# Will this change to a Trainium2 kernel pass its check?

The kernel runs 3 model parts in a row (loftr, wavlm, wan) on the 8 cores of one Trainium2 chip. It is written with Tile and Bass and kept as a source tree under src/, which a build step joins into one file. The check builds it, runs it in the instruction-level simulator with the race detector on, and compares the outputs with a reference. The source before the change passes.

## The change

~~~diff
--- a/src/schedule.py
+++ b/src/schedule.py
@@ -39,39 +39,38 @@
     with s.block(h, "stream_loftr_o", gate=l["l_got"]):
         loftr_front.later_loads(s, l, ins, ("o", "mup"))
     loftr.queries(h, k, l)
-    with h.section("small_wavlm", [s.late]):
-        wavlm_loads.small_loads(h, s.late, nc.scalar, k, w, ins)
     loftr.prefix(h, k, l)
     exchange.scatter(tc, (l["l_pab"][:, :], l["l_pre"][:, :]), pattern=exchange.ROWS)
     loftr.inside(h, k, l)
     wan.mem_columns(h, k, n)
-    with h.section("small_wan", [s.late]):
-        wan_loads.vector_rows(h, s.late, nc.scalar, k["rows2"], ins)
-    with s.block(h, "stream_wavlm", gate=l["l_pab"]):
+    with s.block(h, "stream_wavlm", gate=l["l_pab"], small=s.late):
         loftr_front.later_loads(s, l, ins, ("mdown",))
+        wavlm_loads.bias_loads(s.late, nc.sync, w, ins)
         wavlm_loads.loads(s, w, ins, ("k", "v", "q"))
+        wavlm_loads.small_loads(h, s.late, nc.sync, k, w, ins)
+        wan_loads.vector_rows(h, s.late, nc.sync, k["rows2"], ins)
         wan_loads.slot_columns(h, s, n, ins)
     loftr.closing(h, k, l, n)
     with s.block(h, "stream_wavlm_o"):
         wavlm_loads.loads(s, w, ins, ("o",))
-    wavlm.vector_table(h, k, w)
-    wan.cond(h, k, n)
     wavlm.project(h, s, k, w, l["l_y"], l["l_y"][:, :, 0:NA])
     exchange.gather(tc, (flat(w["w_kg"]), flat3(w["w_ks"])), (w["w_vg"][:, :, :], w["w_vs"][:, :]))
     loftr.rows_out(h, k, l)
-    wan.keep_warm(h, k, 14)
+    wavlm.vector_table(h, k, w)
+    wan.keep_warm(h, k, 10)
     exchange.quiet_gather(
         tc, n["n_kv2g"][:, :, :, :, :].rearrange("p t a r c -> p (t a) r c"), flat(n["n_kvs2"], "p t a c -> p (t a) c"),
         "R p j c -> S p j R c", w["w_vg"][:, :, :])
-    wavlm.attention(h, s, k, w, l["l_y"], l["l_y"][:, :, 0:NA])
+    wavlm.attention(h, k, w, l["l_y"], l["l_y"][:, :, 0:NA])
     with s.block(h, "stream_mod", gate=w["w_vg"], small=s.late):
         wavlm_loads.ffn_loads(s, w, ins)
         wan_loads.mod_columns(s, n, ins, 0)
         wan_loads.mod_columns(s, n, ins, 1)
         wan_loads.late_small(h, s.late, nc.sync, n, ins)
     exchange.gather(tc, *((flat(w[f"w_xg{c}"]), flat3(w[f"w_nb{c}"])) for c in range(2)))
+    wan.cond(h, k, n)
     wan.modulation(h, k, n)
-    wan.cross_keys(h, k, n)
+    wan.rope_tables(h, k, n)
     exchange.gather(tc, (n["n_modg"][:, :].rearrange("p (r c) -> p r c", r=8), n["n_msend"][:, :]), stream="mod")
     exchange.quiet_gather(tc, y0_all[:, :, :], l["l_ynat"][:, :], "R p f -> S R p f", w["w_xg1"][:, :, :, :])
     with s.block(h, "stream_slots", gate=w["w_xg1"]):
@@ -79,44 +78,47 @@
     wavlm.feed_forward(h, k, w)
     exchange.scatter(tc, *((flat(w[f"w_parts{c}"]), flat(w[f"w_part{c}"])) for c in range(2)))
     wan.spread(h, k, n)
-    wan.fold(h, n, range(0, 6))
+    wan.fold(h, n, range(0, 3))
     wan.keep_warm(h, k, 8)
     with s.block(h, "stream_o", gate=w["w_parts1"]):
-        wan_loads.square(s, n, ins, "o", range(0, 2))
+        wan_loads.square(s, n, ins, "cq", range(3, 4))
     wavlm.finish(h, k, w)
     wan.input_norm(h, k, n, w)
     exchange.gather(tc, (flat(n["n_ng"]), flat3(n["n_wn"])))
-    wan.rope_tables(h, k, n)
+    wan.fold(h, n, range(3, 6))
+    wan.keep_warm(h, k, 12)
     with s.block(h, "stream_cq", gate=n["n_ng"]):
-        wan_loads.square(s, n, ins, "cq", range(3, 4))
-        wan_loads.square(s, n, ins, "o", range(2, 3))
-    wan.keep_warm(h, k, 8)
+        wan_loads.square(s, n, ins, "o", range(0, 2))
     wan.queries_keys(h, k, n)
     exchange.gather(tc, (n["n_sg"][:, :], n["n_srow"][:, :]), pattern="R p f -> S (R p) f")
     wan.values_rope(h, k, n)
     wan.keep_warm(h, k, 6, bank=5)
     with s.block(h, "stream_co", gate=n["n_sg"]):
-        wan_loads.square(s, n, ins, "o", range(3, 4))
-        wan_loads.square(s, n, ins, "co", range(0, 2))
+        wan_loads.square(s, n, ins, "o", range(2, 4))
+        wan_loads.square(s, n, ins, "co", range(0, 3))
     wan.self_attention(h, k, n)
     exchange.scatter(tc, (flat(n["n_recv"]), flat(n["n_send"])))
-    wan.keep_warm(h, k, 10)
+    wan.normal_keys(h, k, n)
+    wan.turn_keys(h, k, n)
+    wan.keep_warm(h, k, 3)
     wan.zeros(h, n)
     wavlm.rows_out(h, k, w)
     with s.block(h, "stream_last", gate=n["n_recv"]):
-        wan_loads.square(s, n, ins, "co", range(2, 4))
+        wan_loads.square(s, n, ins, "co", range(3, 4))
     wan.token_stages(h, k, n, w)
     with s.block(h, "stream_ffn"):
         wan_loads.feed_forward(s, n, ins)
     exchange.gather(tc, *((flat(n[f"n_hg{c}"]), flat3(n[f"n_h3{c}"])) for c in range(4)))
     exchange.quiet_gather(tc, y1_all[:, :, :], w["w_ynat"][:, :], "R p f -> S R p f", n["n_hg3"][:, :, :, :])
+    y0 = outs[0]
+    gate = nc.sync.keepalive_nop([nc.sync.lower_ap(n["n_hg3"][:, :, :, :])])
+    with tc.issue_after(gate.ins):
+        nc.sync.dma_start(out=y0[0:512, :].rearrange("(r p) f -> r p f", p=NA), in_=y0_all[:, 0:NA, :])
+        nc.sync.dma_start(out=y0[512:640, :].rearrange("(r p) f -> r p f", p=NB), in_=y0_all[:, NA:, :])
+        nc.sync.dma_start(out=outs[1][:, :].rearrange("(r p) f -> r p f", p=NA), in_=y1_all[:, :, :])
     wan.keep_warm(h, k, 10)
     wan.feed_forward(h, k, n)
     exchange.scatter(tc, *((flat(n[f"n_parts{c}"]), flat(n[f"n_part{c}"])) for c in range(4)))
-    y0 = outs[0]
-    nc.scalar.dma_start(out=y0[0:512, :].rearrange("(r p) f -> r p f", p=NA), in_=y0_all[:, 0:NA, :])
-    nc.scalar.dma_start(out=y0[512:640, :].rearrange("(r p) f -> r p f", p=NB), in_=y0_all[:, NA:, :])
-    nc.scalar.dma_start(out=outs[1][:, :].rearrange("(r p) f -> r p f", p=NA), in_=y1_all[:, :, :])
     wan.finish(h, k, n)
     exchange.gather(tc, (n["n_yall"][:, :, :], n["n_ynat"][:, :]))
     for half in range(2):
--- a/src/wan/crosskv.py
+++ b/src/wan/crosskv.py
@@ -34,29 +34,26 @@
         lane, copy = (act, nc.scalar.copy) if tt else (dve, nc.vector.tensor_copy)
         lane.wait(h.pe, counts[tt])
         lane.holds(t["n_kvs2"], at=lane.up(copy(t["n_kvs2"][:, tt, :, :], bank[:, 0:384].rearrange("p (a c) -> p a c", a=2))))
-def keys(h, k, t, banks):
+def _rows(t, tt):
+    return t["n_kv2g"][:, tt, 0, :, :].rearrange("p r c -> p (r c)")
+def normal_keys(h, k, t):
+    nc, act, dve = h.nc, h.act, h.dve
+    vecs = k["vecs2"]
+    nc.vector.tensor_tensor(t["n_gg"][:, :], vecs[:, G_CQ : G_CQ + 12], vecs[:, G_CK : G_CK + 12], ALU.mult)
+    for tt in range(2):
+        act.then(nc.scalar.activation(t["n_junk"][:, :], _rows(t, tt), ACT.Square, accum_out=t["n_r2"][:, tt : tt + 1]))
+    dve.wait(act, norms.rsqrt(h, t["n_r2"][:, :], t["n_r2"][:, :], 1.0 / D, EPS))
+    for tt in range(2):
+        ins = nc.vector.tensor_scalar(_rows(t, tt), _rows(t, tt), t["n_r2"][:, tt : tt + 1], None, ALU.mult)
+    dve.up(ins)
+def turn_keys(h, k, t, banks):
     nc, pe, act, dve = h.nc, h.pe, h.act, h.dve
-    vecs = k["vecs2"]
-    dve.up(nc.vector.tensor_tensor(t["n_gg"][:, :], vecs[:, G_CQ : G_CQ + 12], vecs[:, G_CK : G_CK + 12], ALU.mult))
-    gains = dve.n
-    for tt in range(2):
-        src = t["n_kv2g"][:, tt, 0, :, :].rearrange("p r c -> p (r c)")
-        act.then(nc.scalar.activation(t["n_junk"][:, :], src, ACT.Square, accum_out=t["n_r2"][:, tt : tt + 1]))
-    scale = norms.rsqrt(h, t["n_r2"][:, :], t["n_r2"][:, :], 1.0 / D, EPS)
-    dve.wait(act, scale)
-    for tt in range(2):
-        src = t["n_kv2g"][:, tt, 0, :, :].rearrange("p r c -> p (r c)")
-        ins = nc.vector.tensor_scalar(src, src, t["n_r2"][:, tt : tt + 1], None, ALU.mult)
-    pe.wait(dve, dve.up(ins))
-    act.wait(dve, gains)
-    free = {}
-    for b in range(3):
-        bank = banks[b]
+    for b, bank in enumerate(banks):
         view = bank[:, :].bitcast(BF16)
         for i in range(4):
             head = b * 4 + i
             for tt in range(2):
-                src = t["n_kv2g"][:, tt, 0, :, :].rearrange("p r c -> p (r c)")[:, head * 128 : head * 128 + 128]
+                src = _rows(t, tt)[:, head * 128 : head * 128 + 128]
                 ins = nc.tensor.transpose(view[:, i * 256 + tt * 128 : i * 256 + tt * 128 + 128], src, k["ident"][:, :])
         turned = pe.up(ins)
         lane = act if b % 2 else dve
--- a/src/wan/layer.py
+++ b/src/wan/layer.py
@@ -26,12 +26,17 @@
         h.pe.holds(*_names(t, "mem", "memT"), k["ident"], *h.bank[0:3])
         h.act.holds(t["n_memT"], h.bank[1])
         h.dve.holds(t["n_memT"], h.bank[0], h.bank[2])
-def cross_keys(h, k, t):
-    with h.section("wan_keys"):
-        crosskv.keys(h, k, t, h.bank[0:3])
+def normal_keys(h, k, t):
+    with h.section("wan_normal_keys"):
+        crosskv.normal_keys(h, k, t)
+        h.act.holds(*_names(t, "kv2g", "junk", "r2"))
+        h.dve.holds(*_names(t, "kv2g", "gg", "r2"), k["vecs2"])
+def turn_keys(h, k, t):
+    with h.section("wan_turn_keys"):
+        crosskv.turn_keys(h, k, t, h.bank[0:3])
         h.pe.holds(t["n_kv2g"], k["ident"], *h.bank[0:3])
-        h.act.holds(*_names(t, "kv2g", "junk", "r2", "gg", "k2T"), *h.bank[0:3])
-        h.dve.holds(*_names(t, "kv2g", "gg", "r2", "k2T"), k["vecs2"], *h.bank[0:3])
+        h.act.holds(*_names(t, "gg", "k2T"), h.bank[1])
+        h.dve.holds(*_names(t, "gg", "k2T"), h.bank[0], h.bank[2])
 def spread(h, k, t):
     with h.section("wan_spread"):
         mod.slot_bias(h, k, t, h.bank[5], mod.spread(h, t))
--- a/src/wan/plan.py
+++ b/src/wan/plan.py
@@ -14,7 +14,7 @@
     ("n_wf", [128, 6, 6, 128], BF16, "WF", 0),
     ("n_mem", [128, 2, 1536], BF16, "W2", 36864),
     ("n_memT", [128, 12, 256], BF16, "W2", 27648),
-    ("n_junk", [128, 1536], BF16, "W1", 66048),
+    ("n_junk", [128, 1536], BF16, "AC", 33472),
     ("n_junk32", [128, 2, 3, 128], F32, "W2", 30720),
     ("n_kvs2", [128, 2, 2, 192], BF16, "AC", 31232),
     ("n_kv2g", [128, 2, 2, 8, 192], BF16, "WM", 0),
--- a/src/wavlm/attend.py
+++ b/src/wavlm/attend.py
@@ -2,14 +2,15 @@
 from src.common import attend
 from src.wavlm.config import N
 BF16 = mybir.dt.bfloat16
-def window_attention(h, s, k, t):
+def window_attention(h, k, t):
     nc, pe, act, dve = h.nc, h.pe, h.act, h.dve
     first = (h.me(nc.tensor) // 4) * 4
-    window = h.me(nc.sync) // 4
+    mine = h.me(nc.gpsimd) // 4
     vg = t["w_vg"][:, :, :].rearrange("p (w a b) f -> p w a b f", w=2, a=2)
     for b in range(2):
-        s.v.up(nc.sync.dma_start(out=t["w_vn"][b * 64 : b * 64 + 64, :, :], in_=vg[:, window, :, b, :]), 16)
-    s.v.holds(t["w_vn"], t["w_vg"])
+        ins = nc.gpsimd.tensor_copy(t["w_vn"][b * 64 : b * 64 + 64, :, :], vg[:, mine, :, b, :])
+    values = h.pool.up(ins)
+    h.pool.holds(t["w_vn"], t["w_vg"], at=values)
     def score(pair, out):
         nc.tensor.matmul(out, lhsT=k["flip"][:, :], rhs=t["w_pos"][:, pair, :], start=True, stop=False, skip_group_check=True)
         return nc.tensor.matmul(
@@ -19,7 +20,7 @@
     done = attend.weights(
         h, k, score=score, banks=h.bank[0:3], p=t["w_p"], pT=t["w_pT"], neg=t["w_neg"], total=t["w_sum"], turn_banks=h.bank[3:5],
     )
-    pe.wait(s.v, s.v.n)
+    pe.wait(h.pool, values)
     for part in range(2):
         bank = h.bank[part]
         pe.wait(*done[part])
--- a/src/wavlm/layer.py
+++ b/src/wavlm/layer.py
@@ -21,10 +21,10 @@
         h.nc.gpsimd.memset(k["rows2"][:, :], 0.0)
         h.pool.up(h.nc.gpsimd.memset(t["w_qbd"][:, :, :, :], 0.0))
         h.pool.holds(t["w_qbd"], k["rows2"])
-def attention(h, s, k, t, src, view):
-    with h.section("wavlm_attend", [s.v]):
+def attention(h, k, t, src, view):
+    with h.section("wavlm_attend"):
         used = [*h.bank[0:5], *h.bank[6:8]]
-        attend.window_attention(h, s, k, t)
+        attend.window_attention(h, k, t)
         close.project(h, k, t, view)
         h.table(GELU)
         h.pe.holds(*_names(t, "kg", "qbd", "pos", "p", "vn", "pT", "mixT", "wo", "bias", "x1b", "sq"), *used)
--- a/src/wavlm/qkv.py
+++ b/src/wavlm/qkv.py
@@ -9,13 +9,15 @@
 def ffn_loads(s, t, ins):
     for name in ("up", "down"):
         s.halves(("w", name), t["w_w" + name], ins["wavlm_w_" + name], parts=1)
+def bias_loads(lane, engine, t, ins):
+    for i, b in enumerate(("b_q", "b_k", "b_v", "b_o", "b_down")):
+        if b != "b_v":
+            lane.up(engine.dma_start(out=t["w_bias"][:, i, :], in_=ins["wavlm_" + b].rearrange("(n p) -> n p", p=128)), 16)
+    lane.up(engine.dma_start(out=t["w_bv"][0:1, :], in_=ins["wavlm_b_v"].unsqueeze(0)), 16)
+    lane.holds(t["w_bias"], t["w_bv"])
 def small_loads(h, lane, engine, k, t, ins):
     def up(dst, src):
         lane.up(engine.dma_start(out=dst, in_=src), 16)
-    for i, b in enumerate(("b_q", "b_k", "b_v", "b_o", "b_down")):
-        if b != "b_v":
-            up(t["w_bias"][:, i, :], ins["wavlm_" + b].rearrange("(n p) -> n p", p=128))
-    up(t["w_bv"][0:1, :], ins["wavlm_b_v"].unsqueeze(0))
     me = h.me(engine)
     pos = ins["wavlm_pos_bias"]
     for hh in range(2):
@@ -24,7 +26,7 @@
     for name, row in (("g_a", 0), ("b_a", 6), ("g_m", 12), ("b_m", 18), ("b_up", 24)):
         vec = ins["wavlm_" + name].rearrange("(n p) -> n p", p=128)
         up(k["rows2"][row : row + vec.shape[0], :], vec)
-    lane.holds(t["w_bias"], t["w_pos"], t["w_bv"], k["rows2"])
+    lane.holds(t["w_pos"], k["rows2"])
 def project(h, s, k, t, x):
     nc, pe, act, dve = h.nc, h.pe, h.act, h.dve
     def product(bank, name, row):
~~~

## Review

The first question is what order src/schedule.py issues before the change and where lanes such as s.late are created.

~~~text
$ cat -n src/schedule.py | sed -n '1,80p'
1	from src.common import consts, exchange
2	from src.common.arena import Arena, BF16
3	from src.common.lanes import Hands, Lane
4	from src.common.stream import Stream
5	from src.loftr import front as loftr_front
6	from src.loftr import layer as loftr
7	from src.loftr import plan as loftr_plan
8	from src.loftr.config import NA, NB
9	from src.wan import layer as wan
10	from src.wan import loads as wan_loads
11	from src.wan import plan as wan_plan
12	from src.wavlm import layer as wavlm
13	from src.wavlm import plan as wavlm_plan
14	from src.wavlm import qkv as wavlm_loads
15	def flat(t, pattern="p a b c -> p a (b c)"):
16	    return t[:, :, :, :].rearrange(pattern)
17	def flat3(t):
18	    return t[:, :, :].rearrange("p a b -> p (a b)")
19	def run(tc, ins, outs):
20	    nc = tc.nc
21	    arena = Arena(nc)
22	    h = Hands(tc)
23	    s = Stream(tc)
24	    s.small, s.rows, s.late, s.v = (Lane(tc, None, n) for n in ("small", "rows", "late", "v"))
25	    k = arena.plan(consts.ROWS)
26	    l, w, n = arena.plan(loftr_plan.ROWS), arena.plan(wavlm_plan.ROWS), arena.plan(wan_plan.ROWS)
27	    ins = {name: v[:] for name, v in ins.items()}
28	    ins["table"] = nc.inline_tensor(consts.table_data(), name="table_in")[:, :]
29	    ins["percore"] = nc.inline_tensor(consts.per_core_data().reshape(8 * 128, consts.PER_CORE), name="percore_in")[:, :]
30	    y0_all = nc.dram_tensor("y0_all", [8, 80, 768], BF16)
31	    y1_all = nc.dram_tensor("y1_all", [8, 64, 768], BF16)
32	    loftr.opening(h, s, k, l, ins)
33	    with s.block(h, "stream_loftr", small=s.late):
34	        wan_loads.mem_rows(s, n, ins)
35	        wan_loads.cross_columns(s, n, ins)
36	        wan_loads.bias_rows(s.late, nc.sync, n, ins)
37	    wavlm.zeros(h, k, w)
38	    exchange.scatter(tc, (l["l_got"][:, :], l["l_send"][:, :]), pattern=exchange.ROWS)
39	    with s.block(h, "stream_loftr_o", gate=l["l_got"]):
40	        loftr_front.later_loads(s, l, ins, ("o", "mup"))
41	    loftr.queries(h, k, l)
42	    with h.section("small_wavlm", [s.late]):
43	        wavlm_loads.small_loads(h, s.late, nc.scalar, k, w, ins)
44	    loftr.prefix(h, k, l)
45	    exchange.scatter(tc, (l["l_pab"][:, :], l["l_pre"][:, :]), pattern=exchange.ROWS)
46	    loftr.inside(h, k, l)
47	    wan.mem_columns(h, k, n)
48	    with h.section("small_wan", [s.late]):
49	        wan_loads.vector_rows(h, s.late, nc.scalar, k["rows2"], ins)
50	    with s.block(h, "stream_wavlm", gate=l["l_pab"]):
51	        loftr_front.later_loads(s, l, ins, ("mdown",))
52	        wavlm_loads.loads(s, w, ins, ("k", "v", "q"))
53	        wan_loads.slot_columns(h, s, n, ins)
54	    loftr.closing(h, k, l, n)
55	    with s.block(h, "stream_wavlm_o"):
56	        wavlm_loads.loads(s, w, ins, ("o",))
57	    wavlm.vector_table(h, k, w)
58	    wan.cond(h, k, n)
59	    wavlm.project(h, s, k, w, l["l_y"], l["l_y"][:, :, 0:NA])
60	    exchange.gather(tc, (flat(w["w_kg"]), flat3(w["w_ks"])), (w["w_vg"][:, :, :], w["w_vs"][:, :]))
61	    loftr.rows_out(h, k, l)
62	    wan.keep_warm(h, k, 14)
63	    exchange.quiet_gather(
64	        tc, n["n_kv2g"][:, :, :, :, :].rearrange("p t a r c -> p (t a) r c"), flat(n["n_kvs2"], "p t a c -> p (t a) c"),
65	        "R p j c -> S p j R c", w["w_vg"][:, :, :])
66	    wavlm.attention(h, s, k, w, l["l_y"], l["l_y"][:, :, 0:NA])
67	    with s.block(h, "stream_mod", gate=w["w_vg"], small=s.late):
68	        wavlm_loads.ffn_loads(s, w, ins)
69	        wan_loads.mod_columns(s, n, ins, 0)
70	        wan_loads.mod_columns(s, n, ins, 1)
71	        wan_loads.late_small(h, s.late, nc.sync, n, ins)
72	    exchange.gather(tc, *((flat(w[f"w_xg{c}"]), flat3(w[f"w_nb{c}"])) for c in range(2)))
73	    wan.modulation(h, k, n)
74	    wan.cross_keys(h, k, n)
75	    exchange.gather(tc, (n["n_modg"][:, :].rearrange("p (r c) -> p r c", r=8), n["n_msend"][:, :]), stream="mod")
76	    exchange.quiet_gather(tc, y0_all[:, :, :], l["l_ynat"][:, :], "R p f -> S R p f", w["w_xg1"][:, :, :, :])
77	    with s.block(h, "stream_slots", gate=w["w_xg1"]):
78	        wan_loads.square(s, n, ins, "cq", range(0, 3))
79	    wavlm.feed_forward(h, k, w)
80	    exchange.scatter(tc, *((flat(w[f"w_parts{c}"]), flat(w[f"w_part{c}"])) for c in range(2)))
~~~

The question here is how lanes count, wait and hold tiles, and what a section does with them at its end.

~~~text
$ cat -n src/common/lanes.py | sed -n '1,49p'
1	from contextlib import contextmanager
2	LN_EXP, GELU = "natural_log_exp_and_others", "gelu_apprx_tanh_and_others"
3	class Lane:
4	    def __init__(self, tc, engine, name):
5	        self.e, self.sem, self.n, self.held = engine, tc.alloc_semaphore(name), 0, []
6	    def up(self, ins, by=1):
7	        ins.then_inc(self.sem, by)
8	        self.n += by
9	        return self.n
10	    def then(self, ins):
11	        self.wait(self, self.up(ins))
12	        return self.n
13	    def wait(self, lane, count):
14	        if count:
15	            self.e.wait_ge(lane.sem, count)
16	    def holds(self, *tensors, at=None):
17	        self.held.append((at, [t[:] for t in tensors]))
18	class Hands:
19	    def __init__(self, tc):
20	        self.tc, self.nc = tc, tc.nc
21	        nc = tc.nc
22	        self.pe, self.act, self.dve, self.pool = (
23	            Lane(tc, e, n) for e, n in ((nc.tensor, "pe"), (nc.scalar, "act"), (nc.vector, "dve"), (nc.gpsimd, "pool"))
24	        )
25	        self.sp = Lane(tc, nc.sync, "sp")
26	        self.lanes = [self.pe, self.act, self.dve, self.pool, self.sp]
27	        self._me = {}
28	        self.bank = [nc.alloc_psum_tensor(f"bank{i}", [128, 512]) for i in range(8)]
29	    def me(self, engine):
30	        key = str(engine.engine)
31	        if key not in self._me:
32	            self._me[key] = engine.partition_id()
33	        return self._me[key]
34	    def table(self, name):
35	        self.nc.scalar.preload_act_table_set(name)
36	    @contextmanager
37	    def section(self, name, extra=()):
38	        done = {}
39	        lanes = [*self.lanes, *extra]
40	        for lane in lanes:
41	            lane.n, lane.held = 0, []
42	        with self.tc.tile_critical(name=name, done=done):
43	            yield
44	            for lane in lanes:
45	                assert lane.n or not lane.held, f"{name}: {lane.sem} holds tensors but never counts"
46	                if lane.n:
47	                    done[(lane.sem, lane.n)] = []
48	                for at, tensors in lane.held:
49	                    done.setdefault((lane.sem, at or lane.n), []).extend(tensors)
~~~

The question here is where n_junk, n_kv2g, n_kvs2 and their neighbours in region AC are placed.

~~~text
$ cat -n src/wan/plan.py | sed -n '1,72p'
1	from src.common.arena import BF16, F32
2	ROWS = [
3	    ("n_wmod", [128, 12, 1152], BF16, "W1", 36864),
4	    *((f"n_wo{q}", [128, 3, 1536], BF16, "W1", 9216 * q) for q in range(4)),
5	    *((f"n_wcq{q}", [128, 3, 1536], BF16, "W1", 36864 + 9216 * q) for q in range(4)),
6	    *((f"n_wco{q}", [128, 3, 1536], BF16, "W2", 9216 * q) for q in range(4)),
7	    ("n_wup", [128, 12, 560], BF16, "W1", 0),
8	    ("n_wdown", [112, 5, 1536], BF16, "W1", 13440),
9	    *((f"n_hg{c}", [128, 8, 3, 64], BF16, "W1", 36864 + 3072 * c) for c in range(4)),
10	    *((f"n_part{c}", [128, 8, 3, 64], BF16, "W1", 49152 + 3072 * c) for c in range(4)),
11	    *((f"n_parts{c}", [128, 8, 3, 64], BF16, "W1", 61440 + 3072 * c) for c in range(4)),
12	    ("n_raw", [128, 12, 3, 256], BF16, "W1", 0),
13	    ("n_wckv", [128, 12, 384], BF16, "WM", 18432),
14	    ("n_wf", [128, 6, 6, 128], BF16, "WF", 0),
15	    ("n_mem", [128, 2, 1536], BF16, "W2", 36864),
16	    ("n_memT", [128, 12, 256], BF16, "W2", 27648),
17	    ("n_junk", [128, 1536], BF16, "W1", 66048),
18	    ("n_junk32", [128, 2, 3, 128], F32, "W2", 30720),
19	    ("n_kvs2", [128, 2, 2, 192], BF16, "AC", 31232),
20	    ("n_kv2g", [128, 2, 2, 8, 192], BF16, "WM", 0),
21	    ("n_k2T", [128, 12, 256], BF16, "WM", 12288),
22	    ("n_modg", [128, 72], F32, "CK", 15456),
23	    ("n_mods", [128, 72], F32, "CK", 15744),
24	    ("n_sc", [128, 12], BF16, "CK", 16032),
25	    ("n_mod0", [128, 12], BF16, "CK", 16064),
26	    ("n_bslot", [128, 8], F32, "CK", 16096),
27	    ("n_btmp", [128, 6], F32, "CK", 16320),
28	    ("n_msend", [128, 9], F32, "CK", 16160),
29	    ("n_gg", [128, 12], F32, "CK", 16224),
30	    ("n_r2", [128, 2], F32, "CK", 16288),
31	    ("n_bias", [12, 4, 128], BF16, "CK", 7264),
32	    ("n_bckv", [1, 384], BF16, "CK", 5152),
33	    ("n_wn", [128, 6, 64], BF16, "AC", 29888),
34	    ("n_ng", [128, 8, 6, 64], BF16, "W2", 18432),
35	    ("n_csn", [128, 12, 64], BF16, "W1", 64512),
36	    ("n_dup", [128, 12, 128], BF16, "W2", 24576),
37	    ("n_cs", [128, 2, 768], BF16, "WM", 24576),
38	    ("n_kq", [128, 1792], BF16, "AC", 0),
39	    ("n_rot", [128, 1792], BF16, "AC", 3584),
40	    ("n_sqr", [128, 2, 512], BF16, "AC", 7168),
41	    ("n_t1", [128, 2, 512], BF16, "AC", 9216),
42	    ("n_t2", [128, 2, 512], BF16, "AC", 33472),
43	    ("n_rk", [128, 512], F32, "AC", 11264),
44	    ("n_p", [128, 3, 512], BF16, "AC", 13312),
45	    ("n_v", [128, 4, 256], BF16, "AC", 16384),
46	    ("n_pT", [128, 4, 768], BF16, "WM", 18432),
47	    ("n_srow", [1, 1024], BF16, "AC", 25280),
48	    ("n_sg", [8, 1024], BF16, "AC", 31424),
49	    ("n_neg", [128, 6], F32, "AC", 23296),
50	    ("n_tot", [128, 6], F32, "AC", 23328),
51	    ("n_rq", [128, 6], F32, "AC", 23360),
52	    ("n_send", [128, 8, 2, 64], BF16, "AC", 18432),
53	    ("n_recv", [128, 8, 2, 64], BF16, "AC", 20480),
54	    ("n_mixB", [128, 4, 64], BF16, "AC", 22784),
55	    ("n_x2", [128, 12, 64], F32, "W2", 36864),
56	    ("n_x2b", [128, 12, 64], BF16, "W2", 39936),
57	    ("n_x3", [128, 12, 64], F32, "W2", 41472),
58	    ("n_x3b", [128, 12, 64], BF16, "W2", 44544),
59	    ("n_q2p", [128, 6, 4, 64], BF16, "AC", 0),
60	    ("n_p2", [128, 6, 256], BF16, "AC", 3072),
61	    ("n_pT2", [128, 12, 128], BF16, "AC", 6144),
62	    ("n_cmix", [128, 12, 64], BF16, "AC", 9216),
63	    ("n_c", [128, 12, 64], F32, "AC", 10752),
64	    ("n_sq", [128, 12, 64], BF16, "AC", 13824),
65	    ("n_n", [128, 12, 64], BF16, "AC", 15360),
66	    *((f"n_h3{c}", [128, 3, 64], BF16, "AC", 16896 + 384 * c) for c in range(4)),
67	    ("n_rs", [128, 64], F32, "AC", 22528),
68	    ("n_hid", [112, 5, 512], BF16, "WM", 18432),
69	    ("n_y", [128, 12, 64], BF16, "AC", 0),
70	    ("n_ynat", [128, 768], BF16, "AC", 3072),
71	    ("n_yall", [128, 8, 768], BF16, "WM", 0),
72	]
~~~

The files answered: schedule order, lanes zeroed per section, and n_junk at AC 33472 after the change, where line 42 places n_t2. Hazards named: n_junk over AC neighbours; s.late mixed into stream_wavlm; moved rope tables and cq 3 loads; pool partition copies. What is the rest of the schedule?

~~~text
$ cat -n src/schedule.py | sed -n '76,124p'
76	    exchange.quiet_gather(tc, y0_all[:, :, :], l["l_ynat"][:, :], "R p f -> S R p f", w["w_xg1"][:, :, :, :])
77	    with s.block(h, "stream_slots", gate=w["w_xg1"]):
78	        wan_loads.square(s, n, ins, "cq", range(0, 3))
79	    wavlm.feed_forward(h, k, w)
80	    exchange.scatter(tc, *((flat(w[f"w_parts{c}"]), flat(w[f"w_part{c}"])) for c in range(2)))
81	    wan.spread(h, k, n)
82	    wan.fold(h, n, range(0, 6))
83	    wan.keep_warm(h, k, 8)
84	    with s.block(h, "stream_o", gate=w["w_parts1"]):
85	        wan_loads.square(s, n, ins, "o", range(0, 2))
86	    wavlm.finish(h, k, w)
87	    wan.input_norm(h, k, n, w)
88	    exchange.gather(tc, (flat(n["n_ng"]), flat3(n["n_wn"])))
89	    wan.rope_tables(h, k, n)
90	    with s.block(h, "stream_cq", gate=n["n_ng"]):
91	        wan_loads.square(s, n, ins, "cq", range(3, 4))
92	        wan_loads.square(s, n, ins, "o", range(2, 3))
93	    wan.keep_warm(h, k, 8)
94	    wan.queries_keys(h, k, n)
95	    exchange.gather(tc, (n["n_sg"][:, :], n["n_srow"][:, :]), pattern="R p f -> S (R p) f")
96	    wan.values_rope(h, k, n)
97	    wan.keep_warm(h, k, 6, bank=5)
98	    with s.block(h, "stream_co", gate=n["n_sg"]):
99	        wan_loads.square(s, n, ins, "o", range(3, 4))
100	        wan_loads.square(s, n, ins, "co", range(0, 2))
101	    wan.self_attention(h, k, n)
102	    exchange.scatter(tc, (flat(n["n_recv"]), flat(n["n_send"])))
103	    wan.keep_warm(h, k, 10)
104	    wan.zeros(h, n)
105	    wavlm.rows_out(h, k, w)
106	    with s.block(h, "stream_last", gate=n["n_recv"]):
107	        wan_loads.square(s, n, ins, "co", range(2, 4))
108	    wan.token_stages(h, k, n, w)
109	    with s.block(h, "stream_ffn"):
110	        wan_loads.feed_forward(s, n, ins)
111	    exchange.gather(tc, *((flat(n[f"n_hg{c}"]), flat3(n[f"n_h3{c}"])) for c in range(4)))
112	    exchange.quiet_gather(tc, y1_all[:, :, :], w["w_ynat"][:, :], "R p f -> S R p f", n["n_hg3"][:, :, :, :])
113	    wan.keep_warm(h, k, 10)
114	    wan.feed_forward(h, k, n)
115	    exchange.scatter(tc, *((flat(n[f"n_parts{c}"]), flat(n[f"n_part{c}"])) for c in range(4)))
116	    y0 = outs[0]
117	    nc.scalar.dma_start(out=y0[0:512, :].rearrange("(r p) f -> r p f", p=NA), in_=y0_all[:, 0:NA, :])
118	    nc.scalar.dma_start(out=y0[512:640, :].rearrange("(r p) f -> r p f", p=NB), in_=y0_all[:, NA:, :])
119	    nc.scalar.dma_start(out=outs[1][:, :].rearrange("(r p) f -> r p f", p=NA), in_=y1_all[:, :, :])
120	    wan.finish(h, k, n)
121	    exchange.gather(tc, (n["n_yall"][:, :, :], n["n_ynat"][:, :]))
122	    for half in range(2):
123	        dst = outs[2][:, half * 768 : half * 768 + 768].rearrange("(r p) f -> p r f", p=NA)
124	        (nc.sync, nc.scalar)[half].dma_start(out=dst, in_=n["n_yall"][half * 64 : half * 64 + 64, :, :])
~~~

Lines 76 to 124 gave the rest: n_wco2 is loaded in stream_last before the change and in stream_co after it, and the three output copies move from nc.scalar to nc.sync behind a nop on n_hg3. Which pages describe issue_after, keepalive_nop and tile_critical?

~~~text
$ grep -rnE 'issue_after|keepalive_nop|def tile_critical|wait_inc' docs
(library or docs, not printed)
~~~

The grep pointed to docs/trainium-docs/programming-models/02-tile.md, lines 120 to 177, 328, 329 and 556, for critical sections, the dropped wait and queue placement. How does a section with a done map wait at entry, and what does it publish to later users of its tiles?

~~~text
$ cat -n docs/trainium-docs/programming-models/02-tile.md | sed -n '108,180p'
(library or docs, not printed)
~~~

Who lists the tiles that the moved sections of src/wan/layer.py touch?

~~~text
$ cat -n src/wan/layer.py | sed -n '1,75p'
1	from src.common import ffn
2	from src.common.lanes import GELU, LN_EXP
3	from src.common.warm import warm
4	from src.wan import close, crosskv, mod, qkv, rope, selfatt, tokens
5	from src.wan.config import B_UP, KA, KB, KT, QA, QB, UP_ROWS, UP_TILES
6	def _names(t, *ns):
7	    return [t["n_" + n] for n in ns]
8	def cond(h, k, t):
9	    with h.section("wan_cond"):
10	        mod.silu(h, k, t)
11	        h.table(LN_EXP)
12	        h.act.holds(t["n_mods"], k["vecs2"])
13	        h.dve.holds(*_names(t, "sc", "mods"), k["vecs2"])
14	def modulation(h, k, t):
15	    with h.section("wan_mod"):
16	        mod.columns(h, k, t, h.bank[7])
17	        h.pe.holds(*_names(t, "wmod", "sc"), h.bank[7])
18	        h.dve.holds(t["n_msend"], k["vecs2"], h.bank[7])
19	def keep_warm(h, k, count, bank=7):
20	    with h.section("warm"):
21	        warm(h, k, h.bank[bank], count)
22	        h.pe.holds(k["ident"], h.bank[bank])
23	def mem_columns(h, k, t):
24	    with h.section("wan_mem"):
25	        crosskv.turn_mem(h, k, t, h.bank[0:3])
26	        h.pe.holds(*_names(t, "mem", "memT"), k["ident"], *h.bank[0:3])
27	        h.act.holds(t["n_memT"], h.bank[1])
28	        h.dve.holds(t["n_memT"], h.bank[0], h.bank[2])
29	def cross_keys(h, k, t):
30	    with h.section("wan_keys"):
31	        crosskv.keys(h, k, t, h.bank[0:3])
32	        h.pe.holds(t["n_kv2g"], k["ident"], *h.bank[0:3])
33	        h.act.holds(*_names(t, "kv2g", "junk", "r2", "gg", "k2T"), *h.bank[0:3])
34	        h.dve.holds(*_names(t, "kv2g", "gg", "r2", "k2T"), k["vecs2"], *h.bank[0:3])
35	def spread(h, k, t):
36	    with h.section("wan_spread"):
37	        mod.slot_bias(h, k, t, h.bank[5], mod.spread(h, t))
38	        h.pe.holds(*_names(t, "raw", "mod0"), h.bank[5])
39	        h.dve.holds(*_names(t, "mod0", "modg", "mods", "bslot", "btmp"), k["vecs2"], k["percore"], h.bank[5])
40	def fold(h, t, rows):
41	    with h.section("wan_fold"):
42	        mod.fold(h, t, rows)
43	        h.act.holds(*_names(t, "raw", "mods", "junk32"))
44	        h.dve.holds(*_names(t, "raw", "mods", "wf", "junk32"))
45	def rope_tables(h, k, t):
46	    with h.section("wan_tables"):
47	        rope.tables(h, k, t, h.bank[4:6])
48	        h.pe.holds(t["n_dup"], k["ident"], *h.bank[4:6])
49	        h.act.holds(t["n_cs"], h.bank[5])
50	        h.dve.holds(*_names(t, "csn", "dup", "cs"), h.bank[4])
51	def input_norm(h, k, t, w):
52	    with h.section("wan_input"):
53	        close.input_norm(h, k, t, w, lambda i: None)
54	        h.pe.holds(w["w_y"], w["w_sq"], k["ones"], *h.bank[6:8])
55	        h.act.holds(w["w_c"], w["w_sq"], w["w_rs"], h.bank[7])
56	        h.dve.holds(w["w_y"], w["w_c"], w["w_rs"], t["n_wn"], *h.bank[6:8])
57	def queries_keys(h, k, t):
58	    with h.section("wan_qk"):
59	        qkv.project(h, k, t)
60	        h.pe.holds(*_names(t, "ng", "wf", "sqr"), k["cols"], *h.bank[0:6])
61	        h.act.holds(*_names(t, "sqr", "bslot"), *h.bank[0:6])
62	        h.dve.holds(*_names(t, "kq", "bslot"), k["vecs2"], *h.bank[0:6])
63	def values_rope(h, k, t):
64	    with h.section("wan_rope"):
65	        done = []
66	        for i, slot in enumerate((KA, KB, QA, QB)):
67	            done.append(rope.rotate(
68	                h, k, t, at=qkv.AT[slot], n=qkv.WIDTH[slot], bank=h.bank[i], buffer=i % 2, free=done[i - 2] if i > 1 else 0,
69	                table=512 if slot == QB else 0))
70	        qkv.values(h, t)
71	        h.pe.holds(*_names(t, "ng", "wf", "kq"), k["swap"], *h.bank[0:4], *h.bank[6:8])
72	        h.act.holds(t["n_v"], *h.bank[6:8])
73	        h.pool.holds(*_names(t, "kq", "cs", "t1"))
74	        h.dve.holds(*_names(t, "v", "cs", "t1", "t2", "rot"), *h.bank[0:4], *h.bank[6:8])
75	def self_attention(h, k, t):
~~~

How do keys, rsqrt results and the bank transposes order themselves in the body of src/wan/crosskv.py, and is the dictionary free used after its removal?

~~~text
$ cat -n src/wan/crosskv.py | sed -n '1,71p'
1	import math
2	from concourse import mybir
3	from src.common import norms
4	from src.wan.config import D, EPS, G_CK, G_CQ
5	ALU, ACT = mybir.AluOpType, mybir.ActivationFunctionType
6	BF16 = mybir.dt.bfloat16
7	def turn_mem(h, k, t, banks):
8	    nc, pe, act, dve = h.nc, h.pe, h.act, h.dve
9	    for b, bank in enumerate(banks):
10	        view = bank[:, :].bitcast(BF16)
11	        for i in range(4):
12	            for tt in range(2):
13	                at = i * 256 + tt * 128
14	                src = t["n_mem"][:, tt, (b * 4 + i) * 128 : (b * 4 + i) * 128 + 128]
15	                ins = nc.tensor.transpose(view[:, at : at + 128], src, k["ident"][:, :])
16	        turned = pe.up(ins)
17	        lane, copy = (act, nc.scalar.copy) if b % 2 else (dve, nc.vector.tensor_copy)
18	        lane.wait(pe, turned)
19	        have = lane.up(copy(t["n_memT"][:, b * 4 : b * 4 + 4, :], view.rearrange("p (k r) -> p k r", r=256)))
20	        pe.wait(lane, have)
21	def project(h, k, t, banks):
22	    nc, pe = h.nc, h.pe
23	    counts = []
24	    for tt, bank in enumerate(banks):
25	        out = bank[:, 0:384]
26	        nc.tensor.matmul(out, lhsT=k["ones"][0:1, :], rhs=t["n_bckv"][0:1, :], start=True, stop=False)
27	        for kk in range(12):
28	            ins = nc.tensor.matmul(out, lhsT=t["n_memT"][:, kk, tt * 128 : tt * 128 + 128], rhs=t["n_wckv"][:, kk, :], start=False, stop=kk == 11)
29	        counts.append(pe.up(ins))
30	    return counts
31	def store(h, t, banks, counts):
32	    nc, act, dve = h.nc, h.act, h.dve
33	    for tt, bank in enumerate(banks):
34	        lane, copy = (act, nc.scalar.copy) if tt else (dve, nc.vector.tensor_copy)
35	        lane.wait(h.pe, counts[tt])
36	        lane.holds(t["n_kvs2"], at=lane.up(copy(t["n_kvs2"][:, tt, :, :], bank[:, 0:384].rearrange("p (a c) -> p a c", a=2))))
37	def keys(h, k, t, banks):
38	    nc, pe, act, dve = h.nc, h.pe, h.act, h.dve
39	    vecs = k["vecs2"]
40	    dve.up(nc.vector.tensor_tensor(t["n_gg"][:, :], vecs[:, G_CQ : G_CQ + 12], vecs[:, G_CK : G_CK + 12], ALU.mult))
41	    gains = dve.n
42	    for tt in range(2):
43	        src = t["n_kv2g"][:, tt, 0, :, :].rearrange("p r c -> p (r c)")
44	        act.then(nc.scalar.activation(t["n_junk"][:, :], src, ACT.Square, accum_out=t["n_r2"][:, tt : tt + 1]))
45	    scale = norms.rsqrt(h, t["n_r2"][:, :], t["n_r2"][:, :], 1.0 / D, EPS)
46	    dve.wait(act, scale)
47	    for tt in range(2):
48	        src = t["n_kv2g"][:, tt, 0, :, :].rearrange("p r c -> p (r c)")
49	        ins = nc.vector.tensor_scalar(src, src, t["n_r2"][:, tt : tt + 1], None, ALU.mult)
50	    pe.wait(dve, dve.up(ins))
51	    act.wait(dve, gains)
52	    free = {}
53	    for b in range(3):
54	        bank = banks[b]
55	        view = bank[:, :].bitcast(BF16)
56	        for i in range(4):
57	            head = b * 4 + i
58	            for tt in range(2):
59	                src = t["n_kv2g"][:, tt, 0, :, :].rearrange("p r c -> p (r c)")[:, head * 128 : head * 128 + 128]
60	                ins = nc.tensor.transpose(view[:, i * 256 + tt * 128 : i * 256 + tt * 128 + 128], src, k["ident"][:, :])
61	        turned = pe.up(ins)
62	        lane = act if b % 2 else dve
63	        lane.wait(pe, turned)
64	        for i in range(4):
65	            head = b * 4 + i
66	            out, src, g = t["n_k2T"][:, head, :], view[:, i * 256 : i * 256 + 256], t["n_gg"][:, head : head + 1]
67	            if lane is act:
68	                ins = nc.scalar.activation(out, src, ACT.Copy, scale=g)
69	            else:
70	                ins = nc.vector.tensor_scalar(out, src, g, None, ALU.mult)
71	        lane.up(ins)
~~~

src/wan/layer.py gave the holds; free in the old keys body is assigned at line 52 and does not recur there. Which w_ tiles share bytes with the moved n_junk?

~~~text
$ cat -n src/wavlm/plan.py | sed -n '1,38p'
1	from src.common.arena import BF16, F32
2	ROWS = [
3	    ("w_wk", [128, 6, 768], BF16, "W2", 0),
4	    ("w_wv", [128, 6, 768], BF16, "W2", 9216),
5	    ("w_wq", [128, 6, 768], BF16, "W2", 18432),
6	    ("w_wo", [128, 6, 768], BF16, "W2", 27648),
7	    ("w_wup", [128, 6, 384], BF16, "W2", 36864),
8	    ("w_wdown", [128, 3, 768], BF16, "W2", 41472),
9	    ("w_bias", [6, 5, 128], BF16, "CK", 10336),
10	    ("w_bv", [1, 768], BF16, "CK", 11616),
11	    ("w_mixT", [128, 6, 64], BF16, "CK", 13152),
12	    ("w_vs", [64, 768], BF16, "CK", 13920),
13	    ("w_pos", [128, 6, 256], BF16, "WF", 0),
14	    ("w_qbd", [128, 6, 2, 64], BF16, "WF", 3072),
15	    ("w_vn", [128, 2, 768], BF16, "WF", 4608),
16	    ("w_vg", [64, 8, 768], BF16, "AC", 0),
17	    ("w_kg", [128, 8, 6, 64], BF16, "AC", 12288),
18	    ("w_ks", [128, 6, 64], BF16, "AC", 18432),
19	    ("w_neg", [128, 6], F32, "AC", 19200),
20	    ("w_sum", [128, 6], F32, "AC", 19232),
21	    ("w_x1", [128, 6, 64], F32, "AC", 19456),
22	    ("w_x1b", [128, 6, 64], BF16, "AC", 20992),
23	    ("w_rs", [128, 64], F32, "AC", 21760),
24	    ("w_sq", [128, 6, 64], BF16, "AC", 22016),
25	    ("w_p", [128, 6, 256], BF16, "AC", 25280),
26	    ("w_pT", [128, 12, 128], BF16, "AC", 28352),
27	    ("w_c", [128, 6, 64], F32, "AC", 31424),
28	    ("w_n", [128, 6, 64], F32, "AC", 32960),
29	    *((f"w_nb{c}", [128, 3, 64], BF16, "AC", 34496 + 384 * c) for c in range(2)),
30	    ("w_hid", [128, 3, 512], BF16, "AC", 35264),
31	    *((f"w_xg{c}", [128, 8, 3, 64], BF16, "W2", 3072 * c) for c in range(2)),
32	    *((f"w_part{c}", [128, 8, 3, 64], BF16, "W2", 6144 + 3072 * c) for c in range(2)),
33	    *((f"w_parts{c}", [128, 8, 3, 64], BF16, "W2", 12288 + 3072 * c) for c in range(2)),
34	    ("w_x2", [128, 6, 64], F32, "AC", 25280),
35	    ("w_x2b", [128, 6, 64], BF16, "AC", 26816),
36	    ("w_y", [128, 6, 64], BF16, "AC", 27584),
37	    ("w_ynat", [64, 768], BF16, "AC", 28352),
38	]
~~~

In the window attention, which lanes write and read w_vn?

~~~text
$ cat -n src/wavlm/attend.py | sed -n '1,38p'
1	from concourse import bass, mybir
2	from src.common import attend
3	from src.wavlm.config import N
4	BF16 = mybir.dt.bfloat16
5	def window_attention(h, s, k, t):
6	    nc, pe, act, dve = h.nc, h.pe, h.act, h.dve
7	    first = (h.me(nc.tensor) // 4) * 4
8	    window = h.me(nc.sync) // 4
9	    vg = t["w_vg"][:, :, :].rearrange("p (w a b) f -> p w a b f", w=2, a=2)
10	    for b in range(2):
11	        s.v.up(nc.sync.dma_start(out=t["w_vn"][b * 64 : b * 64 + 64, :, :], in_=vg[:, window, :, b, :]), 16)
12	    s.v.holds(t["w_vn"], t["w_vg"])
13	    def score(pair, out):
14	        nc.tensor.matmul(out, lhsT=k["flip"][:, :], rhs=t["w_pos"][:, pair, :], start=True, stop=False, skip_group_check=True)
15	        return nc.tensor.matmul(
16	            out, lhsT=t["w_qbd"][:, pair, :, :], rhs=t["w_kg"][:, bass.ds(first, 4), pair, :], start=False, stop=True,
17	            skip_group_check=True,
18	        )
19	    done = attend.weights(
20	        h, k, score=score, banks=h.bank[0:3], p=t["w_p"], pT=t["w_pT"], neg=t["w_neg"], total=t["w_sum"], turn_banks=h.bank[3:5],
21	    )
22	    pe.wait(s.v, s.v.n)
23	    for part in range(2):
24	        bank = h.bank[part]
25	        pe.wait(*done[part])
26	        for i in range(3):
27	            pair = part * 3 + i
28	            for rt in range(2):
29	                ins = nc.tensor.matmul(
30	                    bank[:, i * 128 : (i + 1) * 128], lhsT=t["w_vn"][:, rt, pair * 128 : (pair + 1) * 128],
31	                    rhs=t["w_pT"][:, pair * 2 + rt, :], start=rt == 0, stop=rt == 1,
32	                )
33	        mixed = pe.up(ins)
34	        for half, (lane, copy) in enumerate(((act, nc.scalar.copy), (dve, nc.vector.tensor_copy))):
35	            rows = slice(half * 64, half * 64 + 64)
36	            lane.wait(pe, mixed)
37	            src = bank[rows, 0:384].rearrange("p (k n) -> p k n", n=128)[:, :, half * 64 : half * 64 + 64]
38	            lane.up(copy(t["w_mixT"][rows, part * 3 : part * 3 + 3, :], src))
~~~

The attention body waits for the values before its second product. Which waits order w_bias, w_bv and the ring marks in the project body of src/wavlm/qkv.py?

~~~text
$ cat -n src/wavlm/qkv.py | sed -n '1,46p'
1	from concourse import bass, mybir
2	from src.common import matmul
3	from src.common.stream import weight_view
4	from src.wavlm.config import KT, N
5	ALU, ACT = mybir.AluOpType, mybir.ActivationFunctionType
6	def loads(s, t, ins, names):
7	    for name in names:
8	        s.halves(("w", name), t["w_w" + name], ins["wavlm_w_" + name], parts=1)
9	def ffn_loads(s, t, ins):
10	    for name in ("up", "down"):
11	        s.halves(("w", name), t["w_w" + name], ins["wavlm_w_" + name], parts=1)
12	def small_loads(h, lane, engine, k, t, ins):
13	    def up(dst, src):
14	        lane.up(engine.dma_start(out=dst, in_=src), 16)
15	    for i, b in enumerate(("b_q", "b_k", "b_v", "b_o", "b_down")):
16	        if b != "b_v":
17	            up(t["w_bias"][:, i, :], ins["wavlm_" + b].rearrange("(n p) -> n p", p=128))
18	    up(t["w_bv"][0:1, :], ins["wavlm_b_v"].unsqueeze(0))
19	    me = h.me(engine)
20	    pos = ins["wavlm_pos_bias"]
21	    for hh in range(2):
22	        src = bass.AP(pos.tensor, 448 - (me % 4) * 64 + hh * 1023, [[1, 64], [2046, 6], [1, 256]])
23	        up(t["w_pos"][hh * 64 : hh * 64 + 64, :, :], src)
24	    for name, row in (("g_a", 0), ("b_a", 6), ("g_m", 12), ("b_m", 18), ("b_up", 24)):
25	        vec = ins["wavlm_" + name].rearrange("(n p) -> n p", p=128)
26	        up(k["rows2"][row : row + vec.shape[0], :], vec)
27	    lane.holds(t["w_bias"], t["w_pos"], t["w_bv"], k["rows2"])
28	def project(h, s, k, t, x):
29	    nc, pe, act, dve = h.nc, h.pe, h.act, h.dve
30	    def product(bank, name, row):
31	        matmul.bias_cols(nc, bank[:, 0:384], t["w_bias"][:, row, :], k["pick64"], 6, N)
32	        done = pe.up(matmul.weight_cols(nc, bank, t["w_" + name], x, range(KT), 6, N))
33	        return done, bank[:, 0:384].rearrange("p (k n) -> p k n", n=N)
34	    done, view = product(h.bank[2], "wk", 1)
35	    act.wait(pe, done)
36	    act.holds(t["w_ks"], at=act.up(nc.scalar.copy(t["w_ks"][:, :, :], view)))
37	    done = pe.up(matmul.token_rows(nc, h.bank[3:5], x, t["w_wv"], t["w_bv"], k["ones"], KT, N, 384))
38	    dve.wait(pe, done)
39	    for part in range(2):
40	        ins = nc.vector.tensor_copy(t["w_vs"][:, part * 384 : part * 384 + 384], h.bank[3 + part][0:N, 0:384])
41	    dve.holds(t["w_vs"], at=dve.up(ins))
42	    done, view = product(h.bank[5], "wq", 0)
43	    act.wait(pe, done)
44	    act.up(nc.scalar.activation(t["w_qbd"][0:64, :, 0, :], view[0:64], ACT.Copy, scale=0.125))
45	    dve.wait(pe, done)
46	    dve.up(nc.vector.tensor_scalar(t["w_qbd"][64:128, :, 1, :], view[64:128], 0.125, None, ALU.mult))
~~~

src/wavlm/qkv.py reads w_bias and w_bv without a ring mark. The shift of b equal 1 in the gpsimd copy is open. Does the library refuse a Pool instruction whose input and output start at different partitions?

~~~text
$ grep -rnE '(Pool|POOL|GpSimd|gpsimd).{0,80}(start partition|partition start|same partition|different partition|cross.partition|partition shift|start_partition)|(start partition|partition start|same partition|different partition|start_partition).{0,80}(Pool|POOL|GpSimd|gpsimd)' lib/concourse
(nothing)
~~~

The last grep printed no line, so no refusal of a Pool copy across partitions was found in lib/concourse by that pattern, and the simulator's handling of it stays open. The remaining question for the run is whether the moved loads, tiles and copies keep every order that the lines read support.

## Verdict

1. The change moves small loads to nc.sync, w_vn copies to gpsimd, and splits or moves cond, keys, tables, folds, cq 3, co 2 and output copies.
2. n_junk: AC 33472 + 1536*2 = 36544. It overlaps w_n, w_nb, w_hid and n_t2, which are used in other sections; n_sg ends at 31424 + 2048 = 33472.
3. n_wco2 (W2 18432 to 27648) covers n_ng and n_dup. pe lists n_ng in wan_qk and wan_rope, traced before stream_co.
4. n_wcq3 (W1 64512) follows rope_tables, which lists n_csn on dve. n_cs (WM 24576 to 27648) is above n_pT, which ends at 24576.
5. n_wo0 and n_wo1 overlie n_raw; fold 3 to 5 precedes them and lists raw on act and dve.
6. Keys: act squares, rsqrt and dve scaling wait inside normal_keys; turn_keys gets n_kv2g and n_gg through the listed values. Bank 1 is act's, banks 0 and 2 dve's.
7. s.late totals cover w_bias, w_pos and rows2; vector_table follows, and project reads no vecs2 in its body.
8. w_vn: h.pool lists it and pe waits on values. The weightiest open risk is the gpsimd partition shift with a register index; no refusal was found, so it likely works.
9. The moved output copies are issued on sync behind a nop on n_hg3; the first two read y0_all and the third reads y1_all; a hang is unlikely but not closed by lines.

Forecast: passes.

## The check

~~~text
tile_stack_loftr_wavlm_wan.py: 37 modules, 1911 lines
Relative error of output 0 in the simulator: 3.018e-03
Relative error of output 1 in the simulator: 8.436e-03
Relative error of output 2 in the simulator: 8.074e-03
1 passed
~~~

## What the pass rests on

The run passed with relative errors 3.018e-03, 8.436e-03 and 8.074e-03, so the gpsimd copies and the sync output copies worked there. The question of this run is whether the new place of n_junk is what keeps n_wcq3 intact, now that the keys are normalised after its load.

The new n_junk place likely guards n_wcq3. stream_o now loads n_wcq3 at W1 64512 to 73728, before normal_keys writes n_junk, and wan_tokens reads n_wcq3 after that. At the old place, W1 66048 plus 3072 bytes ends at 69120, inside n_wcq3. The load, the squares and the read lie in three sections traced in that order, so the squares likely land on loaded weights without a race. The PE read of n_wcq3 in tokens.queries should then find bytes last written through n_junk and fail as a bad read.

~~~diff
--- a/src/wan/plan.py
+++ b/src/wan/plan.py
@@ -14,7 +14,7 @@
     ("n_wf", [128, 6, 6, 128], BF16, "WF", 0),
     ("n_mem", [128, 2, 1536], BF16, "W2", 36864),
     ("n_memT", [128, 12, 256], BF16, "W2", 27648),
-    ("n_junk", [128, 1536], BF16, "AC", 33472),
+    ("n_junk", [128, 1536], BF16, "W1", 66048),
     ("n_junk32", [128, 2, 3, 128], F32, "W2", 30720),
     ("n_kvs2", [128, 2, 2, 192], BF16, "AC", 31232),
     ("n_kv2g", [128, 2, 2, 8, 192], BF16, "WM", 0),
~~~

Bad read: the build should succeed, and the simulator should stop at a PE matmul in the query projection of wan_tokens that reads n_wcq3, with a message of bytes potentially conflicting with n_junk.

~~~text
tile_stack_loftr_wavlm_wan.py: 37 modules, 1911 lines
E   concourse.bass_interp.WorkerFailure: Worker process crashed during simulation: 1 (exit code 1), 2 (exit code 1), 3 (exit code 1), 4 (exit code 1), 5 (exit code 1), 6 (exit code 1), 7 (exit code 1), 8 (exit code 1)
E   Worker 1 raised RuntimeError: Attempt to read data for sbuf tensor timed_kernel/n_wcq3_192 (id: 105) accessed memory that's potentially conflicting with
E     - timed_kernel/n_junk_216 (debug: Some(OpDebugInfo(OpDebugInfoData { op_name: None, tensorizer_id: None, filename: Some("tile_stack_loftr_wavlm_wan.py"), lineno: Some(25), bass_funcname: Some("common_arena__Arena.place"), kernel_name: Some("test_tile_stack_loftr_wavlm_wan:timed_kernel"), 
E    [len(self.mem_ids) = 186]
E   caused by RuntimeError: in instruction I-2597: OpDebugInfo(OpDebugInfoData { op_name: None, tensorizer_id: None, filename: Some("tile_stack_loftr_wavlm_wan.py"), lineno: Some(222), bass_funcname: Some("common_matmul__weight_cols"), kernel_name: Some("test_tile_stack_loftr_wavlm_wan:timed_kernel"), 
E   (The other workers' errors are in this exception's `raised`, and on stderr.)
1 failed
~~~

## Why

In src/wan/plan.py the change moves n_junk from W1 66048 to AC 33472. In src/schedule.py it loads n_wcq3 (W1 64512 to 73728) in stream_o and traces normal_keys, whose squares write n_junk, after that load. With n_junk in AC the kernel passed. With n_junk alone put back at W1 66048, ending at 69120 inside n_wcq3, all eight workers failed, and worker 1's message names a read of n_wcq3, in weight_cols, potentially conflicting with n_junk. The runs do not isolate the other edits, such as the gpsimd copies into w_vn, the split fold or the output copies on nc.sync. In these versions, the check held where the squares into n_junk were traced before the load of n_wcq3 or n_junk lay in AC, and failed where they overlay n_wcq3 between its load and its read.

Read before the verdict: src/schedule.py:1-80, src/common/lanes.py:1-49, src/wan/plan.py:1-72, src/schedule.py:76-124, docs/trainium-docs/programming-models/02-tile.md:108-180, src/wan/layer.py:1-75, src/wan/crosskv.py:1-71, src/wavlm/plan.py:1-38, src/wavlm/attend.py:1-38, src/wavlm/qkv.py:1-46.
